# Will this change to a Trainium2 kernel pass its check?

The kernel runs 3 model parts in a row (qformer, siglip, santa) on the 8 cores of one Trainium2 chip. It is written with Tile and Bass and kept as a source tree under src/, which a build step joins into one file. The check builds it, runs it in the instruction-level simulator with the race detector on, and compares the outputs with a reference. The source before the change passes.

## The change

~~~diff
--- a/src/common/consts.py
+++ b/src/common/consts.py
@@ -14,7 +14,7 @@
         return nc.inline_tensor(np.eye(128, dtype=np.float32), name="eye"), half
     def fill(self, k, s):
         nc, pool = k.nc, s.pool
-        for view, value in ((self.ones[:], 1.0), (self.epses[:, 0:1], 1e-5), (self.epses[:, 1:2], 1e-6)):
+        for view, value in ((self.epses[:, 0:1], 1e-5), (self.epses[:, 1:2], 1e-6)):
             pool.settle()
             pool.did(nc.gpsimd.memset(view, value))
     def eps(self, value):
--- a/src/common/lines.py
+++ b/src/common/lines.py
@@ -29,7 +29,7 @@
         self.handed.add(tensor.name)
     def counted(self, sem, total, *tensors):
         self.done[(sem, total)] = [t[:] for t in tensors]
-        self.handed |= {t.name for t in tensors}
+        self.handed.update(t.name for t in tensors)
     def __enter__(self):
         self.guard = self.k.tc.tile_critical(name=self.name, done=self.done)
         self.guard.__enter__()
--- a/src/common/setup.py
+++ b/src/common/setup.py
@@ -2,25 +2,31 @@
 from src.qformer import heads
 from src.qformer import load as qformer_load
 def setup(k, p):
-    nc, c, act = k.nc, k.consts, k.nc.scalar
+    nc, c, act, sp = k.nc, k.consts, k.nc.scalar, k.nc.sync
     eye, half = c.tables(nc)
+    with Section(k, "tokens") as s:
+        act.dma_start(out=c.id32[:], in_=eye[:, :]).then_inc(k.eye_sem, 16)
+        for t, sem, (view, source) in zip(p.x_nat, k.x_sems, qformer_load.tokens(k, p)):
+            act.dma_start(out=view, in_=source).then_inc(sem, 16)
+            s.counted(sem, 16, t)
+        nc.vector.memset(k.warm.source[:], 1.0)
+        s.dve.did(nc.vector.memset(c.ones[:], 1.0))
+        nc.vector.wait_ge(k.eye_sem, 16)
+        s.dve.did(nc.vector.tensor_copy(c.ident[:], c.id32[:]))
     act.preload_act_table_set("natural_log_exp_and_others")
     with Section(k, "setup") as s:
-        act.dma_start(out=c.id32[:], in_=eye[:, :]).then_inc(k.eye_sem, 16)
         for view, source in qformer_load.first_vectors(k, k.stack):
             act.dma_start(out=view, in_=source).then_inc(k.setup_sem, 16)
-        k.act_pid = act.partition_id()
-        parts = qformer_load.own_vectors(k, p, k.stack, half)
-        for view, source in parts:
-            act.dma_start(out=view, in_=source).then_inc(k.setup_sem, 16)
-        s.counted(k.setup_sem, 16 * (len(k.stack.parts) + 1), k.stack.raw, p.row_v)
-        nc.vector.wait_ge(k.eye_sem, 16)
-        s.dve.did(nc.vector.tensor_copy(c.ident[:], c.id32[:]))
+        k.pid = sp.partition_id()
+        first, *others = qformer_load.own_vectors(k, p, k.stack, half)
+        for view, source in others:
+            sp.dma_start(out=view, in_=source).then_inc(k.setup_sem, 16)
+        s.counted(k.setup_sem, 16 * len(k.stack.parts), k.stack.raw)
         c.fill(k, s)
-        k.warm.fill(k, s)
         heads.zeros(k, s, p)
         s.pool.settle()
         s.pool.did(nc.gpsimd.memset(k.stack3.raw[:], 0.0))
+    return first
 def more_vectors(k, name, queue, sem, stack, extra=()):
     parts = [*stack.parts, *[x for _, *xs in extra for x in xs]]
     with Section(k, name) as s:
--- a/src/common/stream.py
+++ b/src/common/stream.py
@@ -12,7 +12,7 @@
             if gate is not None:
                 nc.sync.keepalive_nop([nc.sync.lower_ap(gate[:])])
             for view, source in parts:
-                nc.sync.dma_start(out=view, in_=source).then_inc(sem, 16)
+                nc.sync.dma_start(out=view, in_=source, max_dma_last_dim=self.k.dma_run).then_inc(sem, 16)
     def after(self, buffer):
         self.gate = buffer
 
--- a/src/common/warm.py
+++ b/src/common/warm.py
@@ -2,9 +2,6 @@
 class Warm:
     def __init__(self, put, dtype):
         self.source = put("warm", [128, 512], dtype)
-    def fill(self, k, s):
-        s.pool.settle()
-        return s.pool.did(k.nc.gpsimd.memset(self.source[:], 1.0))
 def warm(k, n):
     for _ in range(n):
         k.nc.tensor.matmul(k.arena.bank(BANK), lhsT=k.consts.ones[:], rhs=k.warm.source[:], start=True, stop=True)
--- a/src/qformer/inputs.py
+++ b/src/qformer/inputs.py
@@ -12,8 +12,7 @@
         line.wait(a)
         marks.append(line.did(copy(xT[:, :, slots, tokens], ps.rearrange("p j (c i) -> p j c i", c=slots.stop - slots.start))))
     return marks
-def turn_own(k, s, p, bank, free):
-    s.pe.wait(free)
+def turn_own(k, s, p, bank):
     ps, ins = turn_blocks(k, [p.x_own[:, 128 * j : 128 * j + 128] for j in range(6)], bank, 32)
     a = s.pe.did(ins)
     s.dve.wait(a)
--- a/src/qformer/layer.py
+++ b/src/qformer/layer.py
@@ -10,21 +10,20 @@
 BLOCKS = (128, 128, 128)
 def self_half(k, p):
     with Section(k, "q_self") as s:
-        warm(k, 8)
+        warm(k, 5)
         marks = inputs.turn_x(k, s, p)
         a = k.stack.turn(k, s, 6)
         for line in (s.act, s.dve, s.pool):
             line.wait(a)
         b = heads.mask_bias(k, s, p, "q_b_q", 0)
         s.act.wait(b)
-        marks = self_attention.project(k, s, p, marks)
-        fill = [lambda s: memory.turn(k, s, p, inputs.turn_own(k, s, p, 6, a))]
-        self_attention.run(k, s, p, marks, fill)
+        self_attention.run(k, s, p, self_attention.project(k, s, p, marks), lambda s: memory.turn(k, s, p, a))
     k.x.scatter("mix0", p.mix_got[0][:], p.mix_give[:])
 def first_out(k, p):
     with Section(k, "q_out0") as s:
         k.norm.meet(s, p.r, p.x_give, p.xb)
         s.pe.meet(p.w_o, 0, 1, 2)
+        inputs.turn_own(k, s, p, 3)
         keys = lambda b, *tiles: memory.keys(k, s, p, b, tiles)
         keys(0, 0, 1)
         ps, a = project(k, s, p.w_o, lambda c: p.mix_got[0][:, c, :], 8, 6, 0)
--- a/src/qformer/load.py
+++ b/src/qformer/load.py
@@ -8,37 +8,39 @@
         stack.add("q_" + n, k.ins["qformer_" + n][:], 6)
     return list(stack.parts)
 def own_vectors(k, p, stack, half):
-    own = own_columns(k.act_pid)
+    own = own_columns(k.pid)
     n = len(stack.parts)
-    for name in ("b_q", "b_k"):
+    for name in ("b_k", "b_q"):
         stack.add("q_" + name, k.ins["qformer_" + name][own], 1)
-    stack.add("mask", half[k.act_pid, :], 1)
-    return [*stack.parts[n:], (p.row_v[:], k.ins["qformer_b_v"][own].unsqueeze(0))]
+    stack.add("mask", half[k.pid, :], 1)
+    return [(p.row_v[:], k.ins["qformer_b_v"][own].unsqueeze(0)), *stack.parts[n:]]
 def later_vectors(k, p, stack):
-    i, row = k.ins, lambda ap: ap.unsqueeze(0)
-    stack.add("q_b_cq", i["qformer_b_cq"][own_columns(k.act_pid)], 1)
+    i = k.ins
+    stack.add("q_b_cq", i["qformer_b_cq"][own_columns(k.pid)], 1)
     for n in ("b_co", "g_c", "b_c", "b_down", "g_m", "b_m"):
         stack.add("q_" + n, i["qformer_" + n][:], 6)
     stack.add("q_b_up", i["qformer_b_up"][:], 3)
-    return [(p.rows, (p.rows[:, 0:768], row(i["qformer_b_ck"][:])), (p.rows[:, 768:1536], row(i["qformer_b_cv"][:])))]
-def tokens(k, p, st):
-    for t, (lo, hi) in zip(p.x_nat, ((0, 96), (96, 176), (176, 256))):
-        st.load(t, (t[:], k.ins["qformer_x"][lo:hi, :]))
-def first(k, p, st, pid):
-    x, own = k.ins["qformer_x"], own_columns(pid)
-    for n, t in (("w_k", p.w_k), ("w_q", p.w_q), ("w_v", p.w_v)):
+def memory_rows(k, p, st):
+    row = lambda name: k.ins["qformer_" + name][:].unsqueeze(0)
+    st.load(p.rows, (p.rows[:, 0:768], row("b_ck")), (p.rows[:, 768:1536], row("b_cv")))
+def tokens(k, p):
+    return [(t[:], k.ins["qformer_x"][lo:hi, :]) for t, (lo, hi) in zip(p.x_nat, ((0, 96), (96, 176), (176, 256)))]
+def first(k, p, st, row_v):
+    x, own = k.ins["qformer_x"], own_columns(k.pid)
+    for n, t in (("w_q", p.w_q), ("w_v", p.w_v)):
         st.load(t, (t[:], blocks(k, n)[:, :, own]))
-    st.load(p.x_own, (p.x_own[0:12, :], x[bass.ds(pid * 12, 12), :]), (p.x_own[12:32, :], x[bass.ds(pid * 20 + 96, 20), :]))
+    st.load(p.row_v, row_v)
+    st.load(p.x_own, (p.x_own[0:12, :], x[bass.ds(k.pid * 12, 12), :]), (p.x_own[12:32, :], x[bass.ds(k.pid * 20 + 96, 20), :]))
+    out_weights(k, "w_o", p.w_o, st)
     st.load(p.mem_nat, (p.mem_nat[:], k.ins["qformer_mem"][:, :]))
-    out_weights(k, "w_o", p.w_o, st)
+    memory_rows(k, p, st)
     st.load(p.w_ck, (p.w_ck[:], blocks(k, "w_ck")))
 def out_weights(k, name, t, st):
-    src = k.ins["qformer_" + name]
-    starts = [c // 2 * 192 + c % 2 * 64 for c in range(8)]
-    st.load(t, *[(t[:, c, :], src[at : at + 128, :]) for c, at in enumerate(starts)])
-def cross(k, p, st, pid):
+    src = k.ins["qformer_" + name].rearrange("(j r) c -> r j c", r=192)
+    st.load(t, *[(t[:, e::2, :], src[64 * e : 64 * e + 128, :, :]) for e in range(2)])
+def cross(k, p, st):
     st.load(p.w_cv, (p.w_cv[:], blocks(k, "w_cv")))
-    st.load(p.w_cq, (p.w_cq[:], blocks(k, "w_cq")[:, :, own_columns(pid)]))
+    st.load(p.w_cq, (p.w_cq[:], blocks(k, "w_cq")[:, :, own_columns(k.pid)]))
 def late(k, p, st):
     out_weights(k, "w_co", p.w_co, st)
     st.load(p.w_up, (p.w_up[:], blocks(k, "w_up")))
--- a/src/qformer/memory.py
+++ b/src/qformer/memory.py
@@ -4,12 +4,12 @@
 def starts(c):
     return c // 2 * 192 + c % 2 * 64
 def turn(k, s, p, free):
-    for lo, hi in ((0, 8), (8, 11)):
-        s.pe.wait(free)
-        ps, ins = turn_blocks(k, [p.mem_nat[:, 128 * j : 128 * j + 128] for j in range(lo, hi)], MEMORY[0], 128)
+    s.pe.wait(free)
+    for bank, (lo, hi) in ((MEMORY[0], (0, 8)), (7, (8, 11))):
+        ps, ins = turn_blocks(k, [p.mem_nat[:, 128 * j : 128 * j + 128] for j in range(lo, hi)], bank, 128)
         a = s.pe.did(ins)
         s.act.wait(a)
-        free = s.act.did(k.nc.scalar.copy(p.memT[:, lo:hi, :], ps))
+        s.act.did(k.nc.scalar.copy(p.memT[:, lo:hi, :], ps))
 def keys(k, s, p, b, tiles):
     nc, ps = k.nc, k.arena.bank(MEMORY[b])
     for t in tiles:
--- a/src/qformer/self_attention.py
+++ b/src/qformer/self_attention.py
@@ -16,15 +16,20 @@
     keys = act.did(nc.scalar.activation(p.kT_self[:], kps, ACT.Identity, bias=k.col("q_b_k")))
     m = pe.did(chain(nc, qps, [(p.w_q[:, j, :], p.xT[:, j, :]) for j in range(6)]))
     units = heads.queries(k, s, p, qps, m, "q_b_q", 0)
-    for t in range(2):
+    made = []
+    def values(t):
         chain(nc, vps[:, t, :], [(p.xT[:, j, 128 * t : 128 * t + 128], p.w_v[:, j, :]) for j in range(6)], stop=False)
         m = pe.did(nc.tensor.matmul(vps[:, t, :], lhsT=ones[0:1, :], rhs=p.row_v[:], start=False, stop=True))
-    act.wait(m)
-    return keys, units, act.did(nc.scalar.copy(p.v_self[:], vps))
-def run(k, s, p, marks, fill):
-    keys, units, values = marks
+        if t:
+            act.wait(m)
+            made.append(act.did(nc.scalar.copy(p.v_self[:], vps)))
+    return keys, units, values, made
+def run(k, s, p, work, last):
+    keys, units, values, made = work
+    values(0)
     units = [(p.qz[:, u, :], p.kT_self[:], [keys, *units[u]]) for u in range(3)]
     groups = heads.whole(lambda t: p.v_self[:, t, :])
-    a = attend(k, s, units, 2, (groups, [values]), SCALE, SELF, k.attn.views(3, 2), heads.finish(k, s, p), fill)
+    fill = [lambda s: None, lambda s: values(1), lambda s: None, lambda s: None, last]
+    a = attend(k, s, units, 2, (groups, made), SCALE, SELF, k.attn.views(3, 2), heads.finish(k, s, p), fill)
     s.hand(p.mix_give, a)
 
--- a/src/schedule.py
+++ b/src/schedule.py
@@ -45,6 +45,8 @@
         columns = Columns(self.stack, self.stack2, self.stack3)
         self.col, self.wide = columns.col, columns.wide
         self.stream, self.warm = Stream(self), Warm(put, BF)
+        self.x_sems = [tc.alloc_semaphore(f"x{i}") for i in range(3)]
+        self.dma_run = None
         self.y0_all = self.nc.dram_tensor("y0_all", [256, 768], BF)
         self.y1_all = self.nc.dram_tensor("y1_all", [256, 1152], BF)
         self.w_rest = self.nc.dram_tensor("w_rest", [128, 1152], BF)
@@ -68,15 +70,14 @@
     p, s, t = QformerPlan(m), SiglipPlan(m), SantaPlan(m)
     with tc.manual_schedule():
         k.x = Exchanges(k, NAMES, [*p.shared(), *s.shared(), *t.shared(), k.y0_all, k.y1_all])
-        qformer_load.tokens(k, p, st)
-        setup(k, p)
-        pid = k.nc.sync.partition_id()
-        qformer_load.first(k, p, st, pid)
+        row_v = setup(k, p)
+        st.load(p.w_k, (p.w_k[:], qformer_load.blocks(k, "w_k")[:, :, qformer_load.own_columns(k.pid)]))
+        qformer_load.first(k, p, st, row_v)
         qformer.self_half(k, p)
-        more_vectors(k, "vectors2", k.nc.scalar, k.vector_sems[0], k.stack2, qformer_load.later_vectors(k, p, k.stack2))
+        more_vectors(k, "vectors2", k.nc.sync, k.vector_sems[0], k.stack2, qformer_load.later_vectors(k, p, k.stack2) or ())
         siglip_load.out_rest(k, st)
         st.after(p.mix_got[0])
-        qformer_load.cross(k, p, st, pid)
+        qformer_load.cross(k, p, st)
         qformer.first_out(k, p)
         qformer.values(k, p)
         st.after(p.x_all[0])
~~~

## Review

The diff moves inputs.turn_own from self_half, where it waited on mark a and used bank 6, into first_out with bank 3 and without the wait on mark a. What stands before and after that place in src/qformer/layer.py, and which tiles does the section meet there?

~~~text
$ cat -n src/qformer/layer.py | sed -n '1,60p'
1	from concourse import mybir
2	from src.common.ffn import down, up
3	from src.common.lines import Section
4	from src.common.matmul import blocks_of, fold
5	from src.common.out_proj import project
6	from src.common.warm import warm
7	from src.qformer import cross_attention, heads, inputs, memory, residual, self_attention
8	from src.qformer.plan import CROSS, MEMORY, SELF
9	ALU = mybir.AluOpType
10	BLOCKS = (128, 128, 128)
11	def self_half(k, p):
12	    with Section(k, "q_self") as s:
13	        warm(k, 8)
14	        marks = inputs.turn_x(k, s, p)
15	        a = k.stack.turn(k, s, 6)
16	        for line in (s.act, s.dve, s.pool):
17	            line.wait(a)
18	        b = heads.mask_bias(k, s, p, "q_b_q", 0)
19	        s.act.wait(b)
20	        marks = self_attention.project(k, s, p, marks)
21	        fill = [lambda s: memory.turn(k, s, p, inputs.turn_own(k, s, p, 6, a))]
22	        self_attention.run(k, s, p, marks, fill)
23	    k.x.scatter("mix0", p.mix_got[0][:], p.mix_give[:])
24	def first_out(k, p):
25	    with Section(k, "q_out0") as s:
26	        k.norm.meet(s, p.r, p.x_give, p.xb)
27	        s.pe.meet(p.w_o, 0, 1, 2)
28	        keys = lambda b, *tiles: memory.keys(k, s, p, b, tiles)
29	        keys(0, 0, 1)
30	        ps, a = project(k, s, p.w_o, lambda c: p.mix_got[0][:, c, :], 8, 6, 0)
31	        marks = []
32	        def rest(s):
33	            memory.keys_out(k, s, p, 0, marks[-1])
34	            memory.keys_out(k, s, p, 1, keys(1, 0, 1, 2, 3))
35	        fill = [lambda s: keys(0, 2), lambda s: marks.append(keys(0, 3)), rest]
36	        residual.close(k, s, p, ps, a, ("q_g_a", "q_b_a", None), fill)
37	    k.x.gather("x0", p.x_all[0][:], p.x_give[:].rearrange("p j t -> p (j t)"))
38	    k.x.scatter("k", p.kT[:], p.k_give[:])
39	def values(k, p):
40	    with Section(k, "q_values") as s:
41	        a = k.stack2.turn(k, s, 4)
42	        s.dve.wait(a)
43	        s.dve.did(k.nc.vector.tensor_tensor(p.xb[:], p.xb[:], k.wide("q_b_co", 32), ALU.add))
44	        s.pool.wait(a)
45	        heads.mask_bias(k, s, p, "q_b_cq", 1)
46	        memory.values(k, s, p)
47	    k.x.scatter("v", p.v[:], p.v_give[:])
48	def cross_half(k, p):
49	    with Section(k, "q_cross") as s:
50	        k.attn.meet(s, p.mix_give, p.qz)
51	        s.pe.meet(p.w_cq, p.kT, *CROSS.banks())
52	        cross_attention.run(k, s, p)
53	    k.x.scatter("mix1", p.mix_got[1][:], p.mix_give[:])
54	def ffn(k, p, beside):
55	    with Section(k, "q_ffn") as s:
56	        beside(s)
57	        s.pe.meet(p.w_up, p.w_down, *range(7))
58	        s.act.meet(p.hid, p.y_give)
59	        s.dve.meet(p.y_give)
60	        marks = up(k, s, p.w_up, lambda j: blocks_of(p.x_all[1], 32, j), 6, BLOCKS, lambda m: k.col("q_b_up", m), p.hid, (0, 1, 2))
~~~

Lines 24-36 show that q_out0 meets p.w_o and banks 0, 1 and 2 on s.pe, and calls k.norm.meet with p.r, p.x_give and p.xb; bank 3 is not in the list. Next, src/qformer/inputs.py from the hunk: what does turn_own read and write, and who orders its copies?

~~~text
$ cat -n src/qformer/inputs.py | sed -n '1,40p'
1	from concourse import mybir
2	from src.common.turn import turn_blocks
3	ALU = mybir.AluOpType
4	def turn_x(k, s, p):
5	    nc = k.nc
6	    xT = p.xT[:].rearrange("p j (c i) -> p j c i", i=32)
7	    marks = []
8	    for g, (rows, tokens, slots) in enumerate(((96, slice(0, 12), slice(0, 8)), (80, slice(12, 32), slice(0, 4)), (80, slice(12, 32), slice(4, 8)))):
9	        ps, ins = turn_blocks(k, [p.x_nat[g][:, 128 * j : 128 * j + 128] for j in range(6)], g, rows)
10	        a = s.pe.did(ins)
11	        line, copy = (s.act, nc.scalar.copy) if g == 1 else (s.dve, nc.vector.tensor_copy)
12	        line.wait(a)
13	        marks.append(line.did(copy(xT[:, :, slots, tokens], ps.rearrange("p j (c i) -> p j c i", c=slots.stop - slots.start))))
14	    return marks
15	def turn_own(k, s, p, bank, free):
16	    s.pe.wait(free)
17	    ps, ins = turn_blocks(k, [p.x_own[:, 128 * j : 128 * j + 128] for j in range(6)], bank, 32)
18	    a = s.pe.did(ins)
19	    s.dve.wait(a)
20	    return s.dve.did(k.nc.vector.tensor_tensor(p.xb[:], ps, k.wide("q_b_o", 32), ALU.add))
~~~

The hunk in src/common/lines.py changes one line of counted, and the sections that the diff touches use wait, did, meet, counted, hand and settle. What do these methods do at the start and end of a section, and what does meet wait on?

~~~text
$ cat -n src/common/lines.py | sed -n '1,80p'
1	import re
2	class Line:
3	    def __init__(self, engine, sem, psum):
4	        self.engine, self.sem, self.psum, self.n = engine, sem, psum, 0
5	    def did(self, ins):
6	        ins.then_inc(self.sem, 1)
7	        self.n += 1
8	        return self, self.n
9	    def wait(self, *marks):
10	        for line, n in marks:
11	            self.engine.wait_ge(line.sem, n)
12	    def meet(self, *tensors):
13	        tensors = [self.psum[t] if isinstance(t, int) else t for t in tensors]
14	        self.engine.clobber_nop([self.engine.lower_ap(t[:]) for t in tensors])
15	    def settle(self):
16	        if self.n:
17	            self.engine.wait_ge(self.sem, self.n)
18	class Section:
19	    def __init__(self, k, name):
20	        self.k, self.name, self.done, self.handed = k, name, {}, set()
21	        nc, psum = k.nc, k.arena.psum
22	        engines = {"pe": nc.tensor, "act": nc.scalar, "dve": nc.vector, "pool": nc.gpsimd}
23	        self.pe, self.act, self.dve, self.pool = (Line(e, k.sems[n], psum) for n, e in engines.items())
24	        self.lines = self.pe, self.act, self.dve, self.pool
25	    def hand(self, tensor, *marks):
26	        tensor = self.k.arena.psum[tensor] if isinstance(tensor, int) else tensor
27	        for line, n in marks:
28	            self.done.setdefault((line.sem, n), []).append(tensor[:])
29	        self.handed.add(tensor.name)
30	    def counted(self, sem, total, *tensors):
31	        self.done[(sem, total)] = [t[:] for t in tensors]
32	        self.handed |= {t.name for t in tensors}
33	    def __enter__(self):
34	        self.guard = self.k.tc.tile_critical(name=self.name, done=self.done)
35	        self.guard.__enter__()
36	        return self
37	    def __exit__(self, kind, value, trace):
38	        if kind is None:
39	            tensors = self.k.arena.tensors
40	            for line in self.lines:
41	                if not line.n:
42	                    continue
43	                body = " ".join(str(i) for i in self.k.nc.cur_bb.bb.instructions if str(i.engine) == str(line.engine.engine))
44	                named = dict.fromkeys(re.findall(r"sym_ap\(([^)]*)\)", body))
45	                rest = [tensors[n][:] for n in named if n in tensors and n not in self.handed]
46	                self.done.setdefault((line.sem, line.n), []).extend(rest)
47	        return self.guard.__exit__(kind, value, trace)
~~~

Lines 15-20 of inputs.py: turn_own fills a bank on PE from p.x_own, and the vector engine adds q_b_o into p.xb and marks it. In lines.py, meet is a clobber_nop and each Section counts its own marks from zero. layer.py line 36 calls residual.close: does it wait for the p.xb mark, which first_out now drops?

~~~text
$ cat -n src/qformer/residual.py | sed -n '1,40p'
1	from concourse import mybir
2	from src.common.norm import layer_norm, total
3	ALU = mybir.AluOpType
4	def close(k, s, p, ps, ready, names, fill=(), end=False):
5	    nc, dve, wide = k.nc, s.dve, k.wide
6	    gain, bias, following = names
7	    out, mark = layer_norm(k, s, total(k, ps, p.xb, p.r), [ready], 6, 0, 32, 1e-5, lambda lo, hi: wide(gain, 32, lo, hi), 1, fill)
8	    dve.wait(mark)
9	    if end:
10	        return dve.did(nc.vector.tensor_tensor(p.y0T[:], out, wide(bias, 32), ALU.add))
11	    a = dve.did(nc.vector.tensor_tensor(p.x_give[:], out, wide(bias, 32), ALU.add))
12	    s.hand(p.x_give, a)
13	    dve.did(nc.vector.tensor_tensor(p.xb[:], out, wide(bias, 32), ALU.add))
14	    if following:
15	        dve.settle()
16	        dve.did(nc.vector.tensor_tensor(p.xb[:], p.xb[:], wide(following, 32), ALU.add))
17	    return a
~~~

Those lines show no wait on a turn_own mark: close passes total(k, ps, p.xb, p.r) and only ready, the mark of project, to layer_norm in src/common/norm.py. Which engine does the addition that reads p.xb there, which waits precede it, and what does meet cover?

~~~text
$ cat -n src/common/norm.py | sed -n '1,70p'
1	from concourse import mybir
2	from src.common.arena import BF, F32
3	from src.common.matmul import chain
4	ALU = mybir.AluOpType
5	ACT = mybir.ActivationFunctionType
6	class Norm:
7	    def __init__(self, put):
8	        self.cen, self.out, self.sq = put("n_cen", [128, 288], F32), put("n_out", [128, 288], F32), put("n_sq", [128, 288], BF)
9	        self.near, self.rstd = put("n_near", [128, 288], BF), put("n_rstd", [128, 32], F32)
10	    def meet(self, s, *more):
11	        s.dve.meet(self.near, self.cen, self.sq, *more)
12	        s.act.meet(self.rstd)
13	        s.pool.meet(self.out)
14	def total(k, ps, xb, r):
15	    def make(view):
16	        out = r[:] if view is None else view
17	        ins = k.nc.vector.tensor_tensor(out, ps, xb[:], ALU.add)
18	        return (out, ins) if view is None else ins
19	    return make
20	def layer_norm(k, s, x, ready, own, twice, width, eps, gain, bank, fill=()):
21	    nc, norm, ones = k.nc, k.norm, k.consts.ones
22	    pe, act, dve, pool = s.pe, s.act, s.dve, s.pool
23	    n = own + twice
24	    view = lambda t, m: t[:, 0 : m * width].rearrange("p (j t) -> p j t", t=width)
25	    over = lambda ap, m: ap.unsqueeze(1).broadcast_to([128, m, width])
26	    cen, sq, out, rstd = view(norm.cen, own), view(norm.sq, own), view(norm.out, n), norm.rstd[:, 0:width]
27	    mean, var = (k.arena.bank(b)[:, 0:width] for b in (bank, bank + 1))
28	    fill, near = list(fill), x
29	    if callable(x):
30	        near, total = view(norm.near, own), x
31	        dve.wait(*ready)
32	        pe.wait(dve.did(total(near)))
33	        x, a = total(None)
34	        dve.wait(dve.did(a))
35	    else:
36	        pe.wait(*ready)
37	    if fill:
38	        fill.pop(0)(s)
39	    a = pe.did(chain(nc, mean, [(ones[:], near[:, j, :]) for j in [*range(own), *range(twice)]]))
40	    dve.wait(a)
41	    centered = dve.did(nc.vector.scalar_tensor_tensor(cen, over(mean, own), -1.0 / (128 * n), x, ALU.mult, ALU.add))
42	    pool.wait(centered)
43	    g = pool.did(nc.gpsimd.tensor_tensor(out[:, 0:own, :], cen, gain(0, own), ALU.mult))
44	    if twice:
45	        pool.settle()
46	        g = pool.did(nc.gpsimd.tensor_tensor(out[:, own:n, :], cen[:, 0:twice, :], gain(own, n), ALU.mult))
47	    dve.settle()
48	    a = dve.did(nc.vector.tensor_tensor(sq, cen, cen, ALU.mult))
49	    if fill:
50	        fill.pop(0)(s)
51	    pe.wait(a)
52	    a = pe.did(chain(nc, var, [(ones[:], sq[:, j, :]) for j in [*range(own), *range(twice)]]))
53	    act.wait(a)
54	    a = act.did(nc.scalar.activation(rstd, var, ACT.Ln, scale=1.0 / (128 * n), bias=k.consts.eps(eps)))
55	    act.wait(a)
56	    a = act.did(nc.scalar.activation(rstd, rstd, ACT.Exp, scale=-0.5))
57	    if fill:
58	        fill.pop(0)(s)
59	    dve.wait(a, g)
60	    return out, dve.did(nc.vector.tensor_tensor(out, out, over(rstd, n), ALU.mult))
~~~

Norm lines 31-33: the vector engine waits for ready and then adds p.xb, so no wait on the turn_own mark stands in layer_norm before that read. Whether that matters turns on one rule: which pages in docs/ speak of two instructions on the same engine, races between them, or engine pipelining?

~~~text
$ grep -rnE 'same.engine|race detect|in.order|pipelin|RAW|read.after.write|tile_critical|clobber_nop|drain' docs
(library or docs, not printed)
~~~

The grep pointed to docs/trainium-docs/engines/02-vector-engine.md lines 313-354; line 325 treats a vector read of what the vector instruction just before it wrote, and line 333 treats held instructions, which start once all earlier vector instructions are finished. Does that rule cover the two tensor_tensor instructions on p.xb, where the write has no wait before the read?

~~~text
$ cat -n docs/trainium-docs/engines/02-vector-engine.md | sed -n '311,362p'
(library or docs, not printed)
~~~

The page does not name this pair: for the consecutive vector instructions it measured on trn2 under relaxed ordering, a semaphore, another vector instruction in between or strict ordering each removed the stale read, and it leaves the semaphore to the author of raw Bass. Between turn_own and residual.close, layer.py line 30 runs project from src/common/out_proj.py: does it put a vector wait, or a mark that covers p.xb, into ready?

~~~text
$ cat -n src/common/out_proj.py | sed -n '1,40p'
1	from concourse import mybir
2	from src.common.matmul import chain
3	ALU = mybir.AluOpType
4	def project(k, s, w, mix, n_in, nb, bank):
5	    ps = k.arena.bank(bank)[:, 0 : nb * 32].rearrange("p (j t) -> p j t", t=32)
6	    for j in range(nb):
7	        ins = chain(k.nc, ps[:, j, :], [(w[:, c, 128 * j : 128 * j + 128], mix(c)) for c in range(n_in)])
8	    return ps, s.pe.did(ins)
~~~

project has PE chains alone and returns a PE mark, so ready does not cover the vector write of turn_own. layer.py line 29 also calls memory.keys between turn_own and close: does memory.keys make the vector engine wait on its own mark?

~~~text
$ cat -n src/qformer/memory.py | sed -n '1,50p'
1	from src.common.matmul import chain
2	from src.common.turn import turn_blocks
3	from src.qformer.plan import MEMORY
4	def starts(c):
5	    return c // 2 * 192 + c % 2 * 64
6	def turn(k, s, p, free):
7	    for lo, hi in ((0, 8), (8, 11)):
8	        s.pe.wait(free)
9	        ps, ins = turn_blocks(k, [p.mem_nat[:, 128 * j : 128 * j + 128] for j in range(lo, hi)], MEMORY[0], 128)
10	        a = s.pe.did(ins)
11	        s.act.wait(a)
12	        free = s.act.did(k.nc.scalar.copy(p.memT[:, lo:hi, :], ps))
13	def keys(k, s, p, b, tiles):
14	    nc, ps = k.nc, k.arena.bank(MEMORY[b])
15	    for t in tiles:
16	        at, here = starts(4 * b + t), ps[:, 128 * t : 128 * t + 128]
17	        chain(nc, here, [(p.w_ck[:, j, at : at + 128], p.memT[:, j, :]) for j in range(11)], stop=False)
18	        ins = nc.tensor.matmul(here, lhsT=p.rows[:, at : 128 + at], rhs=k.consts.ones[0:1, :], start=False, stop=True)
19	    return s.pe.did(ins)
20	def keys_out(k, s, p, b, ready):
21	    s.act.wait(ready)
22	    ps = k.arena.bank(MEMORY[b])
23	    a = s.act.did(k.nc.scalar.copy(p.k_give[:, 4 * b : 4 * b + 4, :], ps.rearrange("p (s r) -> p s r", r=128)))
24	    s.hand(MEMORY[b], a)
25	def values(k, s, p):
26	    nc = k.nc
27	    for b, bank in enumerate(MEMORY):
28	        ps = k.arena.bank(bank)[:, 0:384]
29	        chain(nc, ps, [(p.memT[:, j, :], p.w_cv[:, j, 384 * b : 384 * b + 384]) for j in range(11)], stop=False)
30	        a = s.pe.did(nc.tensor.matmul(ps, lhsT=k.consts.ones[0:1, :], rhs=p.rows[:, 768 + 384 * b : 1152 + 384 * b], start=False, stop=True))
31	        give = p.v_give[:].rearrange("p (j e) c -> p j e c", e=2)
32	        line, copy = (s.dve, nc.vector.tensor_copy) if b else (s.act, nc.scalar.copy)
33	        line.wait(a)
34	        for e in range(2):
35	            line.did(copy(give[:, 2 * b : 2 * b + 2, e, :], ps.rearrange("p (j c) -> p j c", c=192)[:, :, 64 * e : 64 * e + 128]))
~~~

memory.keys holds PE matmuls only, so nothing seen between turn_own and norm.py line 32 makes the vector engine wait for its own write of p.xb. What remains is the detector: where does lib/concourse say whether two instructions on one engine count as ordered without a semaphore?

~~~text
$ grep -rnE '[Rr]ace.?[Dd]etect.*(engine|order)|same.engine|detect_race|happens.before|relaxed.order' lib/concourse
(library or docs, not printed)
~~~

The grep pointed to lib/concourse/race_detector.py line 24, whose comment describes the components of a core's clock. Do the lines around it show whether an engine's read counts as ordered behind its own earlier write when no semaphore stands between them?

~~~text
$ cat -n lib/concourse/race_detector.py | sed -n '1,80p'
(library or docs, not printed)
~~~

Those lines hold re-exports from Rust and two type aliases and show no ordering rule. Open are bank 3 in q_out0, bank 7 in memory.turn, and made in self_attention.run. Where are SELF and MEMORY set, how does src pop fill, and which lines settle?

~~~text
$ grep -rnE '(SELF|MEMORY|CROSS|BANK) ?=|SELF, MEMORY|fill\.pop|def (attend|wide|turn_blocks|banks)|settle\(|values\[|wait\(\*' src
src/common/turn.py:2:def turn_blocks(k, views, bank, rows):
src/common/norm.py:31:        dve.wait(*ready)
src/common/norm.py:36:        pe.wait(*ready)
src/common/norm.py:38:        fill.pop(0)(s)
src/common/norm.py:45:        pool.settle()
src/common/norm.py:47:    dve.settle()
src/common/norm.py:50:        fill.pop(0)(s)
src/common/norm.py:58:        fill.pop(0)(s)
src/common/warm.py:1:BANK = 7
src/common/warm.py:6:        s.pool.settle()
src/common/lines.py:15:    def settle(self):
src/common/setup.py:22:        s.pool.settle()
src/common/consts.py:18:            pool.settle()
src/common/vectors.py:28:    def wide(self, name, width, lo=0, hi=None):
src/common/attend.py:9:    def banks(self):
src/common/attend.py:11:def attend(k, s, units, tiles, values, scale, rings, scratch, finish, fill=()):
src/common/attend.py:21:        pe.wait(*ready)
src/common/attend.py:66:        pe.wait(*value_marks)
src/common/attend.py:77:            fill.pop(0)(s)
src/qformer/self_attention.py:13:    pe.wait(*ready)
src/qformer/plan.py:3:SELF = Rings(rows=(0, 1), shifted=(2, 3), sums=(5,), outputs=(4,))
src/qformer/plan.py:4:CROSS = Rings(rows=(0, 1), shifted=(2, 3), sums=(5,), outputs=(4, 6))
src/qformer/plan.py:5:MEMORY = (6, 5)
src/qformer/heads.py:17:        s.pool.settle()
src/qformer/heads.py:20:    s.pool.settle()
src/qformer/heads.py:28:        dve.wait(*marks)
src/qformer/residual.py:15:        dve.settle()
src/santa/residual.py:14:        s.pool.settle()
src/siglip/pack.py:7:            pool.settle()
src/siglip/attention.py:25:    s.pe.wait(*ready)
src/siglip/attention.py:44:        s.dve.wait(*marks)
~~~

The grep set MEMORY to banks 6 and 5, SELF shifted to banks 2 and 3, and BANK in warm to 7. It did not show the bodies of attend or of Columns.wide, so made, bank 7 and bank 3 stay open. The question for the check: does the missing wait on p.xb make it a data race?

## Verdict

1. The change moves turn_own from q_self into q_out0 (src/qformer/layer.py, before line 29), uses bank 3 and drops its returned mark. The vector engine writes p.xb in inputs.py line 20.
2. Before, that write belonged to q_self, a separate section from the one that reads p.xb, and k.norm.meet (layer.py 26, norm.py 10-11) puts a vector clobber_nop on p.xb at the start of q_out0. Likely this held the read behind the earlier write.
3. Now the write follows that meet inside the same section. residual.py line 7 passes p.xb to total; norm.py line 31 waits for ready alone, then line 32 reads p.xb on the vector engine. ready is a PE mark (out_proj.py 6-8), and memory.keys (memory.py 13-19) is PE work. The write's did mark reaches no wait before the read; dve.settle at norm.py 47 comes later.
4. docs 02-vector-engine.md, line 325: in the cases measured on trn2 under relaxed ordering, a vector instruction read stale data from the one just before it when no semaphore stood between; another vector instruction in between or strict ordering also removed this, and raw Bass has to place the semaphore itself.
5. Open: bank 3 belongs to SELF's shifted ring (plan.py 3) and has no meet in q_out0; memory.turn puts its second bank at 7, the bank of warm; attend's use of made was not read; the new queue order was not followed.
6. The unwaited p.xb read weighs most: likely reported as a data race.

Forecast: data race.

## The check

~~~text
tile_stack_qformer_siglip_santa.py: 42 modules, 1347 lines
E   concourse.bass_interp.WorkerRaceCondition: Worker process crashed during simulation: 1 (exit code 1), 2 (exit code 1), 3 (exit code 1), 4 (exit code 1), 5 (exit code 1), 6 (exit code 1), 7 (exit code 1), 8 (exit code 1)
E   Worker 1 raised bass_rust.RaceCondition: Single-core race (core 0)
E   READ(timed_kernel/xb_146) without proper synchronization with prior op WRITE(timed_kernel/xb_146) which is DVE instruction #22, but this READ is only synchronized with DVE instructions through #21.
E   Prior Instruction I-494 : DVE TensorTensor wait:S[DMAHOSTGEN0_88]>=16 out=[dt.float32@timed_kernel/xb_146_set:[[192, 128], [1, 192]]] in=[dt.bfloat16@bank3_set:[[1024, 128], [1, 192]], dt.float32@timed_kernel/stack_cols_108_set:[[21, 128], [1, 6], [0, 32]]] op=AluOpType.add  update:S[line_dve]++1 layer=timed_kernel
E   Current Instruction I-568 : DVE TensorTensor wait:S[line_pe]>=25 out=[dt.bfloat16@timed_kernel/n_near_101_set:[[288, 128], [1, 192]]] in=[dt.float32@bank0_set:[[512, 128], [1, 192]], dt.float32@timed_kernel/xb_146_set:[[192, 128], [1, 192]]] op=AluOpType.add  update:S[line_dve]++1 layer=timed_kernel
E   Prior WRITE AP: PhysicalAccessPattern(ap=[[192, 128], [1, 192]], offset=0, dtype=dt.float32, dynamic_ap_info=None, memref='timed_kernel/xb_146', memsetref='timed_kernel/xb_146_set', shape_register=None, bass_ap=None)
E   Current READ AP: PhysicalAccessPattern(ap=[[192, 128], [1, 192]], offset=0, dtype=dt.float32, dynamic_ap_info=None, memref='timed_kernel/xb_146', memsetref='timed_kernel/xb_146_set', shape_register=None, bass_ap=None)
E   Shadow view of prior WRITE:230
E   Shadow view of current READ:230
E   Prior Instruction Traceback:
E     File "test_sim_stack_qformer_siglip_santa.py", line 1161, in test_tile_stack_qformer_siglip_santa
E       _rtest()
E     File "test_sim_stack_qformer_siglip_santa.py", line 867, in test_tile_stack_qformer_siglip_santa
E       _ret = tile_stack_qformer_siglip_santa_kernel(tc, ins, outs)
E     File "src/main.py:13, in tile_stack_qformer_siglip_santa_kernel
E       schedule__run(tc, ins, outs)
E     File "src/schedule.py:81, in schedule__run
E       qformer_layer__first_out(k, p)
E     File "src/qformer/layer.py:26, in qformer_layer__first_out
E       qformer_inputs__turn_own(k, s, p, 3)
E     File "src/qformer/inputs.py:19, in qformer_inputs__turn_own
E       return s.dve.did(k.nc.vector.tensor_tensor(p.xb[:], ps, k.wide("q_b_o", 32), qformer_inputs__ALU.add))
E   Current Instruction Traceback:
E     File "test_sim_stack_qformer_siglip_santa.py", line 1161, in test_tile_stack_qformer_siglip_santa
E       _rtest()
E     File "test_sim_stack_qformer_siglip_santa.py", line 867, in test_tile_stack_qformer_siglip_santa
E       _ret = tile_stack_qformer_siglip_santa_kernel(tc, ins, outs)
E     File "src/main.py:13, in tile_stack_qformer_siglip_santa_kernel
E       schedule__run(tc, ins, outs)
E     File "src/schedule.py:81, in schedule__run
E       qformer_layer__first_out(k, p)
E     File "src/qformer/layer.py:35, in qformer_layer__first_out
E       qformer_residual__close(k, s, p, ps, a, ("q_g_a", "q_b_a", None), fill)
E     File "src/qformer/residual.py:7, in qformer_residual__close
E       out, mark = common_norm__layer_norm(k, s, common_norm__total(k, ps, p.xb, p.r), [ready], 6, 0, 32, 1e-5, lambda lo, hi: wide(gain, 32, lo, hi), 1, fill)
E     File "src/common/norm.py:32, in common_norm__layer_norm
E       pe.wait(dve.did(total(near)))
E     File "src/common/norm.py:17, in make
E       ins = k.nc.vector.tensor_tensor(out, ps, xb[:], common_norm__ALU.add)
E   caused by RuntimeError: in instruction I-568: OpDebugInfo(OpDebugInfoData { op_name: None, tensorizer_id: None, filename: Some("tile_stack_qformer_siglip_santa.py"), lineno: Some(260), bass_funcname: Some("common_norm__total.<locals>.make"), kernel_name: Some("test_tile_stack_qformer_siglip_santa:timed_kernel"), 
E   (The other workers' errors are in this exception's `raised`, and on stderr.)
1 failed
~~~

## Finding the cause

The check answered yes: the detector reports I-568 at norm.py line 17 reading xb_146 without a wait on I-494 from turn_own. The changed src/qformer/layer.py is now in place. Which lines of first_out stand between turn_own and residual.close, where a vector wait on the returned mark could go?

~~~text
$ cat -n src/qformer/layer.py | sed -n '9,40p'
9	ALU = mybir.AluOpType
10	BLOCKS = (128, 128, 128)
11	def self_half(k, p):
12	    with Section(k, "q_self") as s:
13	        warm(k, 5)
14	        marks = inputs.turn_x(k, s, p)
15	        a = k.stack.turn(k, s, 6)
16	        for line in (s.act, s.dve, s.pool):
17	            line.wait(a)
18	        b = heads.mask_bias(k, s, p, "q_b_q", 0)
19	        s.act.wait(b)
20	        self_attention.run(k, s, p, self_attention.project(k, s, p, marks), lambda s: memory.turn(k, s, p, a))
21	    k.x.scatter("mix0", p.mix_got[0][:], p.mix_give[:])
22	def first_out(k, p):
23	    with Section(k, "q_out0") as s:
24	        k.norm.meet(s, p.r, p.x_give, p.xb)
25	        s.pe.meet(p.w_o, 0, 1, 2)
26	        inputs.turn_own(k, s, p, 3)
27	        keys = lambda b, *tiles: memory.keys(k, s, p, b, tiles)
28	        keys(0, 0, 1)
29	        ps, a = project(k, s, p.w_o, lambda c: p.mix_got[0][:, c, :], 8, 6, 0)
30	        marks = []
31	        def rest(s):
32	            memory.keys_out(k, s, p, 0, marks[-1])
33	            memory.keys_out(k, s, p, 1, keys(1, 0, 1, 2, 3))
34	        fill = [lambda s: keys(0, 2), lambda s: marks.append(keys(0, 3)), rest]
35	        residual.close(k, s, p, ps, a, ("q_g_a", "q_b_a", None), fill)
36	    k.x.gather("x0", p.x_all[0][:], p.x_give[:].rearrange("p j t -> p (j t)"))
37	    k.x.scatter("k", p.kT[:], p.k_give[:])
38	def values(k, p):
39	    with Section(k, "q_values") as s:
40	        a = k.stack2.turn(k, s, 4)
~~~

Those lines show line 26 dropping the mark that turn_own returns, and line 35 calling residual.close with no vector wait between. The patch keeps the mark and waits for it on the vector engine just before line 35. Does the check pass with that wait, or does it report something behind it?

The message names a single-core race on xb_146: I-568, the vector tensor_tensor of norm.py line 17 called from line 32, reads what I-494, the vector tensor_tensor of turn_own in inputs.py line 19, writes. The read is vector work behind a wait on line_pe at 25 or more, and is synchronized with the vector engine through instruction 21, while the write is instruction 22. The change set this off in layer.py line 26: it moved turn_own out of q_self into q_out0 and dropped the mark it returns, so the write and the read of p.xb now lie in one section. residual.close passes ready, a PE mark from project, so norm.py line 31 does not wait for the vector write. The write comes after the p.xb meet of line 24, which therefore cannot cover it.

~~~diff
--- a/src/qformer/layer.py
+++ b/src/qformer/layer.py
@@ -23,7 +23,7 @@
     with Section(k, "q_out0") as s:
         k.norm.meet(s, p.r, p.x_give, p.xb)
         s.pe.meet(p.w_o, 0, 1, 2)
-        inputs.turn_own(k, s, p, 3)
+        own = inputs.turn_own(k, s, p, 3)
         keys = lambda b, *tiles: memory.keys(k, s, p, b, tiles)
         keys(0, 0, 1)
         ps, a = project(k, s, p.w_o, lambda c: p.mix_got[0][:, c, :], 8, 6, 0)
@@ -32,6 +32,7 @@
             memory.keys_out(k, s, p, 0, marks[-1])
             memory.keys_out(k, s, p, 1, keys(1, 0, 1, 2, 3))
         fill = [lambda s: keys(0, 2), lambda s: marks.append(keys(0, 3)), rest]
+        s.dve.wait(own)
         residual.close(k, s, p, ps, a, ("q_g_a", "q_b_a", None), fill)
     k.x.gather("x0", p.x_all[0][:], p.x_give[:].rearrange("p j t -> p (j t)"))
     k.x.scatter("k", p.kT[:], p.k_give[:])
~~~

The race on xb_146 should go away, because the vector engine waits for its own write before the addition reads it. The check likely passes; bank 3, bank 7 and the filling of made were not followed to the end, so a second fault is possible.

~~~text
tile_stack_qformer_siglip_santa.py: 42 modules, 1348 lines
Relative error of output 0 in the simulator: 3.462e-03
Relative error of output 1 in the simulator: 4.530e-03
Relative error of output 2 in the simulator: 5.234e-03
1 passed
~~~

The fix was run again with one part left out at a time (lines of the changed kernel):
- src/qformer/layer.py:26: needed; without it: E   NameError: name 'own' is not defined
- src/qformer/layer.py:35: needed; without it: E   concourse.bass_interp.WorkerRaceCondition: Worker process crashed during simulation: 1 (exit code 1), 2 (exit code 1), 3 (exit code 1), 4 (exit code 1), 5 (exit code 1), 6 (exit code 1), 7 (exit c

## Why

The change moved turn_own from the section q_self into q_out0 in src/qformer/layer.py and dropped the mark it returns. Its vector tensor_tensor now writes p.xb after the section's meet on p.xb, and residual.close has the vector engine read p.xb in src/common/norm.py line 17 behind project's PE mark. The check raised RaceCondition: the read of xb_146 was synchronized with vector instructions only through 21, while the write was instruction 22. With s.dve.wait(own) before residual.close the check passed; with that line alone left out it ended in WorkerRaceCondition again.

In these runs turn_own's write of p.xb and residual.close's read in one section raced behind a PE mark alone and passed with a vector wait on the write's own mark; before the change, the write stood in the earlier section q_self and the check passed.

Read before the verdict: src/qformer/layer.py:1-60, src/qformer/inputs.py:1-40, src/common/lines.py:1-80, src/qformer/residual.py:1-40, src/common/norm.py:1-70, docs/trainium-docs/engines/02-vector-engine.md:311-362, src/common/out_proj.py:1-40, src/qformer/memory.py:1-50, lib/concourse/race_detector.py:1-80.
